# Will this change to a Trainium2 kernel pass its check?

The kernel runs 3 model parts in a row (fastc, vitl, phimoe) on the 8 cores of one Trainium2 chip. It is written with Tile and Bass and kept as a source tree under src/, which a build step joins into one file. The check builds it, runs it in the instruction-level simulator with the race detector on, and compares the outputs with a reference. The source before the change passes.

## The change

~~~diff
--- a/src/common/engines.py
+++ b/src/common/engines.py
@@ -16,9 +16,6 @@
                 self.seen[line] = n
     def now(self):
         return self.sem, self.n
-    def settle(self):
-        if self.n:
-            self.wait((self, self.n))
 class Done:
     def __init__(self):
         self.pe, self.act, self.dve, self.pool, self.more = [], [], [], [], {}
--- a/src/common/norms.py
+++ b/src/common/norms.py
@@ -6,9 +6,11 @@
         n = groups * self.parts * 6 * 4
         self.stats = m.arena.at(name + "_stats", [rows, groups, self.parts, 6], F32, offset)
         offset += (n + 31) // 32 * 32
-        self.mv = m.arena.at(name + "_mv", [rows, groups, 2], F32, offset)
-        self.rstd = m.arena.at(name + "_rstd", [rows, groups], F32, offset + 32)
+        self.mv = m.arena.at(name + "_mv", [128, groups, 2], F32, offset)
+        self.rstd = m.arena.at(name + "_rstd", [128, groups], F32, offset + 32)
         self.xn = m.arena.at(name + "_xn", [rows, groups, width], BF16, offset + 64)
+    def clear(self, m):
+        return m.pool.did(m.nc.gpsimd.memset(self.mv[:, :, :], 1.0))
 def normalize(m, x, s, eps, ready=(None, None)):
     nc, dve, pool = m.nc, m.dve, m.pool
     w = s.width // s.parts
@@ -18,17 +20,16 @@
             dve.wait(ready[g][c] if isinstance(ready[g], list) else ready[g])
             t = dve.did(nc.vector.bn_stats(out=s.stats[:, g, c, :], in_=x[:, g, c * w : (c + 1) * w]))
         dve.wait(t)
-        dve.wait(dve.did(nc.vector.bn_aggr(out=s.mv[:, g, :], in_=s.stats[:, g, :, :])))
-        var.append(dve.did(nc.vector.tensor_scalar(s.mv[:, g, 1:2], s.mv[:, g, 1:2], eps, None, ALU.add)))
+        dve.wait(dve.did(nc.vector.bn_aggr(out=s.mv[0 : s.rows, g, :], in_=s.stats[:, g, :, :])))
+        var.append(dve.did(nc.vector.tensor_scalar(s.mv[0 : s.rows, g, 1:2], s.mv[0 : s.rows, g, 1:2], eps, None, ALU.add)))
     root = []
     for g in range(s.groups):
         pool.wait(var[g])
-        pool.settle()
-        root.append(pool.did(nc.gpsimd.tensor_tensor(s.rstd[:, g : g + 1], s.mv[:, g, 1:2], m.const.half[0 : s.rows, 0:1], ALU.pow)))
+        root.append(pool.did(nc.gpsimd.tensor_tensor(s.rstd[:, g : g + 1], s.mv[:, g, 1:2], m.const.half[:, 0:1], ALU.pow)))
     out = []
     for g in range(s.groups):
         dve.wait(root[g])
-        out.append(dve.did(nc.vector.tensor_scalar(s.xn[:, g, :], x[:, g, :], s.mv[:, g, 0:1], s.rstd[:, g : g + 1], ALU.subtract, ALU.mult)))
+        out.append(dve.did(nc.vector.tensor_scalar(s.xn[:, g, :], x[:, g, :], s.mv[0 : s.rows, g, 0:1], s.rstd[0 : s.rows, g : g + 1], ALU.subtract, ALU.mult)))
     return out
 def turn(m, s, out, banks, xn, gain=None, bias=None, func=ACT.Identity):
     nc, pe = m.nc, m.pe
--- a/src/common/stream.py
+++ b/src/common/stream.py
@@ -1,8 +1,11 @@
-from src.common.engines import section
+from src.common.engines import section, whole
 from src.common.names import BF16
 SLOT = 16384
 RING = 8
 RING_AT = 61440
+def hold(m, tensors):
+    if tensors:
+        m.nc.sync.keepalive_nop([m.nc.sync.lower_ap(whole(t)) for t in tensors])
 class Stream:
     def __init__(self, m):
         self.m, self.loads = m, {}
@@ -14,9 +17,11 @@
         return self.m.arena.at(name, [128, k, n], BF16, RING_AT + (slot % RING) * SLOT + inner)
     def load(self, name, slot, tensor, moves):
         self.loads.setdefault(slot, []).append((name, tensor, moves))
-    def start(self, *slots):
+    def start(self, *slots, behind=()):
         with section(self.m, "load") as done:
+            hold(self.m, behind)
             self.emit(done, *slots)
+            next(iter(done.more.values())).extend(behind)
     def emit(self, done, *slots):
         for s in slots:
             for name, tensor, moves in self.loads.pop(s):
--- a/src/fastc/ffn.py
+++ b/src/fastc/ffn.py
@@ -7,8 +7,8 @@
     cols, rows = HIDDEN // len(up), 16 // len(down)
     key = "b_" + tag + "down"
     with section(m, "ffn_" + tag) as done:
+        xn = normalize(m, x, s, EPS)
         meanwhile.before()
-        xn = normalize(m, x, s, EPS)
         hT = turn(m, s, f.hT, (6, 7), xn, lambda k: f.cols("g_" + tag, k), lambda k: f.cols("b_" + tag, k))
         meanwhile.emit()
         banks, hid = Banks(m, (0, 1, 2, 3)), []
--- a/src/fastc/final.py
+++ b/src/fastc/final.py
@@ -28,11 +28,9 @@
         done.act = [f.hT, m.arena.pairs[3]]
         done.dve = [f.x, f.y0, s.stats, s.mv, s.rstd, s.xn, f.hT, *f.bc.values(), v.bias, v.bv2, v.cols.cols, m.arena.pairs[1], m.arena.pairs[3]]
         done.pool = [s.rstd, s.mv, m.const.half]
-def to_next(m, f, v, y0_all):
+def to_next(m, f, v):
+    everyone(m, [to_all(v.c_all[:, :, :].rearrange("p k (r t) -> p k r t", t=OWN), f.hT[:, :, HALO : HALO + OWN], "R p k t -> S p k R t")])
+def to_rows(m, f, y0_all):
     rows = y0_all[:, :].rearrange("(r g p) f -> g r p f", g=2, p=80)
-    everyone(m, [
-        to_all(v.c_all[:, :, :].rearrange("p k (r t) -> p k r t", t=OWN), f.hT[:, :, HALO : HALO + OWN], "R p k t -> S p k R t"),
-        to_all(rows[0], f.y0[HALO:ROWS, 0, :], "R p f -> S R p f"),
-        to_all(rows[1], f.y0[0:80, 1, :], "R p f -> S R p f"),
-    ])
+    everyone(m, [to_all(rows[0], f.y0[HALO:ROWS, 0, :], "R p f -> S R p f"), to_all(rows[1], f.y0[0:80, 1, :], "R p f -> S R p f")])
 
--- a/src/fastc/start.py
+++ b/src/fastc/start.py
@@ -1,5 +1,6 @@
 from src.common.engines import section
 from src.common.names import ACT, ALU
+from src.common.stream import hold
 from src.fastc.config import HALO, OWN, ROWS, TAPS
 def load_by_core(m, f, done):
     nc, x, edge = m.nc, m.ins["fastc_x"], m.tc.alloc_semaphore("in_edges")
@@ -13,63 +14,61 @@
     table = nc.inline_tensor(m.np.array([[r > 0, r < 7] for r in range(8)], dtype="float32"), name="fc_edges")
     q.dma_start(out=f.mask[:, :], in_=table[m.ds(pid, 1), :].to_broadcast([128, 2])).then_inc(edge, 16)
     done.more.update({(in_x, 64): [f.xin], (edge, 16): [f.mask]})
-def load_rest(m, f, v, h, done, stream):
+def load_rest(m, f, done, stream):
     q, i = m.nc.sync, m.ins
-    in_rows, in_angles, in_out = (m.tc.alloc_semaphore("in_" + k) for k in ("rows", "angles", "out_rows"))
-    stream.emit(done, 0)
+    in_rows, in_angles = (m.tc.alloc_semaphore("in_" + k) for k in ("rows", "angles"))
     f.early.load(m, done, q)
-    stream.emit(done, 1)
+    stream.emit(done, 0, 1)
     for k in f.row_at:
         q.dma_start(out=f.row(k), in_=i["fastc_" + k][0:512].unsqueeze(0)).then_inc(in_rows, 16)
     r = f.late.n - 8
     f.late.load(m, done, q, [(f.late.rows[r : r + 8, 64 * c : 64 * c + 64], i["fastc_b_" + k].rearrange("(h e) -> h e", e=64)) for c, k in enumerate("qk")])
     for j, k in enumerate(("fastc_cos", "fastc_sin")):
         q.dma_start(out=f.angles[:, j, :, :], in_=i[k].rearrange("(g p) n -> p g n", p=80)).then_inc(in_angles, 16)
-    stream.emit(done, 2)
-    for k, t in f.bc.items():
-        q.dma_start(out=t[:, :], in_=i["fastc_" + k].unsqueeze(0).to_broadcast([ROWS, 512])).then_inc(in_out, 16)
-    stream.emit(done, 3, 4, 5, 6, 7)
-    v.load(m, done)
-    h.load(m, done)
-    done.more.update({(in_rows, 16 * len(f.row_at)): [f.rows], (in_angles, 32): [f.angles], (in_out, 32): list(f.bc.values())})
-def start(m, f, v, h, stream):
-    nc, pe, act, pool = m.nc, m.pe, m.act, m.pool
+    stream.emit(done, 2, 3)
+    done.more.update({(in_rows, 16 * len(f.row_at)): [f.rows], (in_angles, 32): [f.angles]})
+def load_small(m, f, v, h):
+    with section(m, "load_small") as done:
+        hold(m, (f.mix_got,))
+        in_out, q = m.tc.alloc_semaphore("in_out_rows"), m.nc.sync
+        for k, t in f.bc.items():
+            q.dma_start(out=t[:, :], in_=m.ins["fastc_" + k].unsqueeze(0).to_broadcast([ROWS, 512])).then_inc(in_out, 16)
+        done.more[(in_out, 32)] = [*f.bc.values(), f.mix_got]
+        v.load(m, done)
+        h.load(m, done)
+def start(m, f, stream):
+    nc, pe, act, dve, pool = m.nc, m.pe, m.act, m.dve, m.pool
     with section(m, "first_loads") as done:
         load_by_core(m, f, done)
-        load_rest(m, f, v, h, done, stream)
+        load_rest(m, f, done, stream)
     with section(m, "start") as done:
         ident, consts = m.const.make(m)
         g = nc.gpsimd
-        pool.did(g.memset(f.rot[:, :], 0.0))
+        f.norm.clear(m)
         pool.did(g.memset(f.V[:, :, 64:65], 1.0))
-        pool.settle()
-        pool.did(g.memset(f.qT[64:128, :], 0.0))
-        pool.did(g.memset(f.kT[64:128, :], 0.0))
-        pool.settle()
-        pool.did(g.memset(f.qT[0:64, 0:HALO], 0.0))
-        pool.did(g.memset(f.qT[0:64, HALO + 1280 :], 0.0))
-        pool.did(g.memset(f.kT[64:65, :], 1.0))
+        pool.did(g.memset(f.qT[:, :], 0.0))
+        pool.wait(consts)
+        pool.did(g.tensor_scalar(f.kT[:, :], m.const.ones[:, 0:1].to_broadcast([128, 1280]), m.const.ident[:, 64:65], None, ALU.mult))
+        dve.did(nc.vector.memset(f.rot[:, :], 0.0))
+        dve.wait(consts, (dve, 1))
         for a in (0, 64):
-            pool.settle()
-            pool.did(g.tensor_copy(out=f.rot[a : a + 32, a + 32 : a + 64], in_=m.const.ident[a : a + 32, a : a + 32]))
-            pool.settle()
-            pool.did(g.tensor_copy(out=f.rot[a + 32 : a + 64, a : a + 32], in_=m.const.minus[a + 32 : a + 64, a + 32 : a + 64]))
+            dve.did(nc.vector.tensor_copy(out=f.rot[a : a + 32, a + 32 : a + 64], in_=m.const.ident[a : a + 32, a : a + 32]))
+            dve.did(nc.vector.tensor_copy(out=f.rot[a + 32 : a + 64, a : a + 32], in_=m.const.minus[a + 32 : a + 64, a + 32 : a + 64]))
         act.wait(consts)
         act.did(nc.scalar.activation(out=f.rinv[:, 0:1], in_=m.const.half[0:ROWS, 0:1], func=ACT.Silu))
-        pe.wait(ident)
-        for c, bank, scaled in ((f.early, 7, ()), (f.taps, 5, (("taps", 0, 36, 0.5),))):
-            c.turn(m, bank, scaled)
-        done.pe = [f.early.rows, f.taps.rows, m.const.ident, m.arena.pairs[2], m.arena.pairs[3]]
         done.act = [m.const.half, f.rinv]
-        done.dve = [f.early.cols, f.taps.cols, m.arena.pairs[2], m.arena.pairs[3]]
-        done.pool = [m.const.ident, m.const.minus, m.const.ones, m.const.half, f.rot, f.qT, f.kT, f.V]
+        done.dve = [m.const.ident, m.const.minus, f.rot]
+        done.pool = [m.const.ident, m.const.minus, m.const.ones, m.const.half, f.qT, f.kT, f.V, f.norm.mv]
 class Meanwhile:
     def __init__(self, m, f):
         self.m, self.f = m, f
     def before(self):
-        pass
+        m, f = self.m, self.f
+        ticks = [c.turn(m, bank, scaled) for c, bank, scaled in ((f.early, 5, ()), (f.taps, 4, (("taps", 0, 36, 0.5),)))]
+        m.act.wait(ticks[0])
+        m.dve.wait(ticks[1])
     def emit(self):
-        m, f, nc, dve, pool = self.m, self.f, self.m.nc, self.m.dve, self.m.pool
+        m, f, nc, dve = self.m, self.f, self.m.nc, self.m.dve
         for k in range(4):
             for j in range(TAPS):
                 dve.did(nc.vector.tensor_scalar(f.diag[:, k, j, :], m.const.ident[:, :], f.taps("taps", 4 * j + k), None, ALU.mult))
@@ -77,9 +76,9 @@
             dve.did(nc.vector.tensor_copy(out=f.wqk[:, :, :, c, :], in_=w[:, :, :].rearrange("p k (h c) -> p k h c", c=64)))
         for j in range(2):
             for g in range(2):
-                pool.did(nc.gpsimd.tensor_copy(out=f.trig[:, j, g, :, :], in_=f.angles[:, j, g, :].unsqueeze(1).to_broadcast([80, 4, 32])))
+                dve.did(nc.vector.tensor_copy(out=f.trig[:, j, g, :, :], in_=f.angles[:, j, g, :].unsqueeze(1).to_broadcast([80, 4, 32])))
     def last(self, done):
         f = self.f
-        done.dve += [f.diag, f.taps.cols, self.m.const.ident, f.wqk, f.wq, f.wk]
-        done.pool += [f.trig, f.angles]
+        done.pe += [f.early.rows, f.taps.rows]
+        done.dve += [f.diag, f.taps.cols, self.m.const.ident, f.wqk, f.wq, f.wk, f.trig, f.angles]
 
--- a/src/phimoe/prepare.py
+++ b/src/phimoe/prepare.py
@@ -1,27 +1,24 @@
 from src.common.engines import section
 from src.common.names import ALU
 from src.phimoe.config import OWN
-def constants(m, h):
+def constants(m, v, h):
     nc, pe, dve, pool, c = m.nc, m.pe, m.dve, m.pool, m.const
-    g, r = nc.gpsimd, h.cols.n - 2
+    g, r = nc.vector, h.cols.n - 2
     cos, sin = h.cols.cols[:, r : r + 1], h.cols.cols[:, r + 1 : r + 2]
     turned = h.cols.turn(m, 5)
-    pool.did(g.tensor_copy(out=h.ident32[:, :], in_=c.ident[:, :]))
-    pool.settle()
+    pool.did(nc.gpsimd.tensor_copy(out=h.ident32[:, :], in_=c.ident[:, :]))
+    v.norm.clear(m)
     for j in range(4):
-        tiles = pool.did(g.tensor_copy(out=h.tiles16[:, j, :], in_=c.ident[0:OWN, 0:OWN]))
-    pool.wait(turned)
-    pool.settle()
-    pool.did(g.tensor_scalar(h.rot[:, :], c.ident[:, :], cos, None, ALU.mult))
-    pool.settle()
-    pool.did(g.tensor_scalar(h.rot[0:64, 64:128], c.ident[0:64, 0:64], sin[0:64, :], None, ALU.mult))
-    pool.settle()
-    pool.did(g.tensor_scalar(h.rot[64:128, 0:64], c.minus[64:128, 64:128], sin[64:128, :], None, ALU.mult))
+        tiles = dve.did(g.tensor_copy(out=h.tiles16[:, j, :], in_=c.ident[0:OWN, 0:OWN]))
+    dve.wait(turned)
+    dve.wait(dve.did(g.tensor_scalar(h.rot[:, :], c.ident[:, :], cos, None, ALU.mult)))
+    dve.did(g.tensor_scalar(h.rot[0:64, 64:128], c.ident[0:64, 0:64], sin[0:64, :], None, ALU.mult))
+    dve.did(g.tensor_scalar(h.rot[64:128, 0:64], c.minus[64:128, 64:128], sin[64:128, :], None, ALU.mult))
     ps = m.arena.bank(4)[0:64, 0:OWN]
     pe.wait(tiles)
     dve.wait(pe.did(nc.tensor.matmul(ps, lhsT=h.tiles16[:, :, :].rearrange("b h c -> b (h c)"), rhs=c.ident[0:OWN, 0:OWN], start=True, stop=True)))
     dve.did(nc.vector.tensor_scalar(h.mask[:, :], ps, 1.0, 1e30, ALU.subtract, ALU.mult))
-def prepare(m, h):
+def prepare(m, v, h):
     nc, pe = m.nc, m.pe
     with section(m, "ph_prepare") as done:
         for j in range(4):
@@ -31,9 +28,9 @@
             line.wait(pe.did(t))
             out = h.keys[:, 4 * j : 4 * j + 4, :, :].rearrange("p b t k -> p (b t k)")
             line.did(nc.scalar.copy(out=out, in_=ps) if line is m.act else nc.vector.tensor_copy(out=out, in_=ps))
-        constants(m, h)
+        constants(m, v, h)
         done.pe = [h.keys, h.cols.rows, h.tiles16, m.const.ident, *m.arena.pairs[0:3]]
         done.act = [h.keys, m.arena.pairs[0]]
-        done.dve = [h.keys, h.cols.cols, h.mask, m.arena.pairs[1], m.arena.pairs[2]]
-        done.pool = [h.ident32, h.rot, h.tiles16, h.cols.cols, m.const.ident, m.const.minus]
+        done.dve = [h.keys, h.cols.cols, h.mask, h.rot, h.tiles16, m.const.ident, m.const.minus, m.arena.pairs[1], m.arena.pairs[2]]
+        done.pool = [h.ident32, v.norm.mv, m.const.ident]
 
--- a/src/schedule.py
+++ b/src/schedule.py
@@ -3,9 +3,9 @@
 from src.fastc import attend as fc_attend
 from src.fastc.conv import conv
 from src.fastc.ffn import ffn
-from src.fastc.final import final, to_next
+from src.fastc.final import final, to_next, to_rows
 from src.fastc.qkv import qkv, to_heads
-from src.fastc.start import Meanwhile, start
+from src.fastc.start import Meanwhile, load_small, start
 from src.fastc.state import Fastc
 from src.phimoe import attend as ph_attend
 from src.phimoe.leave import leave
@@ -23,29 +23,32 @@
     y1_all = nc.dram_tensor("y1_all", [1024, 1024], BF16)
     stream = Stream(m)
     f, v, h = Fastc(m, stream), Vitl(m, stream), Phimoe(m, stream)
-    start(m, f, v, h, stream)
+    start(m, f, stream)
     ffn(m, f, f.xin, "f1", f.f1up, f.f1down, Meanwhile(m, f))
-    stream.start(8, 9)
     qkv(m, f)
     to_heads(m, f)
+    stream.start(4, 5, 6, behind=(f.kT,))
     fc_attend.attend(m, f)
     fc_attend.to_owners(m, f)
+    load_small(m, f, v, h)
+    stream.start(7, 8, 9, behind=(f.mix_got,))
     conv(m, f)
     stream.start(10, 11)
     ffn(m, f, f.x, "f2", f.f2up, f.f2down, Fold(m, v))
-    stream.start(12, 13)
     final(m, f, v)
-    to_next(m, f, v, y0_all)
-    prepare(m, h)
-    nc.sync.dma_start(out=outs[0][:, :], in_=y0_all[:, :])
+    to_next(m, f, v)
+    prepare(m, v, h)
+    stream.start(12, 13, behind=(v.c_all,))
+    to_rows(m, f, y0_all)
     enter(m, v)
     stream.start(14)
     v.load_late(m, y0_all)
+    nc.sync.dma_start(out=outs[0][:, :], in_=y0_all[:, :])
     vl_attend.attend(m, v)
     vl_attend.to_owners(m, v)
     project(m, v)
     stream.start(15)
-    mlp(m, v)
+    mlp(m, v, h.norm)
     stream.start(16, 17)
     ph_enter(m, v, h, y1_all)
     nc.sync.dma_start(out=outs[1][:, :], in_=y1_all[:, :])
--- a/src/vitl/fold.py
+++ b/src/vitl/fold.py
@@ -13,19 +13,16 @@
             t = dve.did(nc.vector.scalar_tensor_tensor(v.folded[:, k, :], v.raw[:, 4 + k, :], c("g_a", 4 + k), v.low[:, :], ALU.mult, ALU.add))
         a = c.at["b_a"]
         dve.did(nc.vector.tensor_copy(out=v.ba16[:, :], in_=c.cols[:, a : a + 8]))
-        pool.settle()
-        for t in (v.qT, v.kT):
-            pool.did(nc.gpsimd.memset(t[64:128, :, :], 0.0))
-        pool.settle()
-        pool.did(nc.gpsimd.memset(v.V[:, :, :, 64:65], 1.0))
-        pool.settle()
-        pool.did(nc.gpsimd.memset(v.kT[64:65, :, :], 1.0))
+        g = nc.gpsimd
+        pool.did(g.memset(v.qT[:, :, :], 0.0))
+        pool.did(g.tensor_scalar(v.kT[:, :, :], m.const.ones[:, 0:1].unsqueeze(2).to_broadcast([128, 2, 1024]), m.const.ident[:, 64:65], None, ALU.mult))
+        pool.did(g.memset(v.V[:, :, :, 64:65], 1.0))
     def last(self, done):
         v = self.v
         done.pe += [v.cols.rows]
         done.act += [v.cols.cols, self.m.arena.pairs[2]]
         done.dve += [v.low, v.raw, v.folded, v.cols.cols, v.ba16]
-        done.pool += [v.qT, v.kT, v.V]
+        done.pool += [v.qT, v.kT, v.V, self.m.const.ones, self.m.const.ident]
 def fold_bias(m, v):
     nc, pe, dve, c = m.nc, m.pe, m.dve, v.cols
     ps = m.arena.bank(2)
--- a/src/vitl/mlp.py
+++ b/src/vitl/mlp.py
@@ -38,9 +38,10 @@
         done.act = [v.mixT, v.hT, v.cols.cols, m.arena.pairs[3]]
         done.dve = [v.mixT, v.hT, v.cols.cols, v.x, v.xr, s.stats, s.mv, s.rstd, s.xn, m.arena.pairs[2], m.arena.pairs[3]]
         done.pool = [s.rstd, s.mv, m.const.half, v.cols.cols, v.x, v.xb, v.b_down]
-def mlp(m, v):
+def mlp(m, v, next_norm):
     nc, pe, act, dve = m.nc, m.pe, m.act, m.dve
     with section(m, "vl_mlp") as done:
+        next_norm.clear(m)
         banks, hid = Banks(m, (0, 1, 2, 3)), []
         for t in range(32):
             b = banks.take()
@@ -63,4 +64,5 @@
         done.pe = [v.up[3], *v.down, v.hT, v.hid, *m.arena.pairs[0:3]]
         done.act = [v.hid, v.cols.cols, m.arena.pairs[0], m.arena.pairs[1]]
         done.dve = [v.y1, v.xb, m.arena.pairs[2]]
+        done.pool = [next_norm.mv]
 
~~~

## Review

The diff removes settle from the engine class, adds hold and behind to Stream.start, and widens mv and rstd to 128 partitions. What do section, wait, did and whole do in src/common/engines.py, where the first hunk lies?

~~~text
$ cat -n src/common/engines.py | sed -n '1,80p'
1	from contextlib import contextmanager
2	class Line:
3	    def __init__(self, sem, engine):
4	        self.engine, self.sem, self.n, self.seen = engine, sem, 0, {}
5	    def did(self, ins):
6	        ins.then_inc(self.sem, 1)
7	        self.n += 1
8	        return self, self.n
9	    def wait(self, *ticks):
10	        for tick in ticks:
11	            if tick is None:
12	                continue
13	            line, n = tick
14	            if self.seen.get(line, 0) < n:
15	                self.engine.wait_ge(line.sem, n)
16	                self.seen[line] = n
17	    def now(self):
18	        return self.sem, self.n
19	    def settle(self):
20	        if self.n:
21	            self.wait((self, self.n))
22	class Done:
23	    def __init__(self):
24	        self.pe, self.act, self.dve, self.pool, self.more = [], [], [], [], {}
25	@contextmanager
26	def section(m, name):
27	    lines = {"pe": m.pe, "act": m.act, "dve": m.dve, "pool": m.pool}
28	    for line in lines.values():
29	        line.n, line.seen = 0, {}
30	    done, table = Done(), {}
31	    with m.tc.tile_critical(name=name, done=table):
32	        yield done
33	        for key, line in lines.items():
34	            tensors = getattr(done, key)
35	            assert line.n > 0 or not tensors, (name, key)
36	            if line.n:
37	                table[(line.sem, line.n)] = [whole(t) for t in tensors]
38	        for key, tensors in done.more.items():
39	            table[key] = [whole(t) for t in tensors]
40	def whole(t):
41	    return t[(slice(None),) * len(t.shape)]
42	class Banks:
43	    def __init__(self, m, banks):
44	        self.m, self.banks, self.turn, self.free = m, banks, 0, {}
45	    def take(self):
46	        b = self.banks[self.turn % len(self.banks)]
47	        self.turn += 1
48	        self.m.pe.wait(self.free.get(b))
49	        return b
50	    def give(self, b, tick):
51	        self.free[b] = tick
~~~

Those lines show that each section restarts the counts at 0 and lists tiles per final count, and that wait skips what was already seen. The diff uses f.norm, f.mix_got, f.bc, f.kT and f.row_at from Fastc. Where does src/fastc/state.py, imported in src/schedule.py, place them?

~~~text
$ cat -n src/fastc/state.py | sed -n '1,75p'
1	from src.common.columns import Columns
2	from src.common.names import BF16, F32
3	from src.common.norms import NormScratch
4	from src.fastc.config import BCAST, BROW, COLS, DIAG, GROUPS, HALO, HT, MASK, MIX, NORM, OWN, ROWS, S, TAPS, TRIG, WINDOW, X
5	KEYS_EARLY = ["g_f1", "b_f1", "b_f1up"]
6	KEYS = ["g_a", "b_a", "g_c", "b_c", "b_pw1", "g_dw", "b_dw", "g_f2", "b_f2", "b_f2up"]
7	ROW_KEYS = ["b_f1down", "b_v", "b_o", "b_pw1", "b_pw2", "b_f2down"]
8	class Fastc:
9	    def __init__(self, m, stream):
10	        at, i = m.arena.at, m.ins
11	        v = lambda k: i["fastc_" + k]
12	        self.early = Columns(m, "fc_early", [(k, v(k)) for k in KEYS_EARLY], COLS)
13	        self.late = Columns(m, "fc", [(k, v(k)) for k in KEYS], COLS + 384, spare=8)
14	        self.taps = Columns(m, "fc_taps", [("taps", v("taps").rearrange("j f -> (j f)"))], COLS + 1024)
15	        self.rows = at("fc_rows", [128, 2, 512], BF16, BROW)
16	        self.row_at = {k: (32 * (j % 4), j // 4) for j, k in enumerate(ROW_KEYS)}
17	        self.bc = {k: at("fc_bc_" + k, [ROWS, 512], BF16, BCAST + 1024 * j) for j, k in enumerate(["g_out", "b_out"])}
18	        self.x = at("fc_x", [ROWS, GROUPS, 512], F32, X)
19	        self.norm = NormScratch(m, "fc_n", ROWS, GROUPS, 512, NORM)
20	        self.hT = at("fc_hT", [128, 4, WINDOW], BF16, HT)
21	        self.diag = at("fc_diag", [128, 4, TAPS, 128], BF16, DIAG)
22	        self.angles = at("fc_angles", [80, 2, 2, 32], BF16, BCAST + 3072)
23	        self.trig = at("fc_trig", [80, 2, 2, 4, 32], BF16, BCAST + 2048)
24	        self.trigT = at("fc_trigT", [128, 2, OWN], BF16, TRIG)
25	        self.rot = at("fc_rot", [128, 128], BF16, TRIG + 640)
26	        self.mask = at("fc_mask", [128, 2], F32, MASK)
27	        self.xin = at("fc_xin", [ROWS, GROUPS, 512], BF16, S)
28	        self.hid = at("fc_hid", [128, 16, WINDOW], BF16, S + 2048)
29	        self.raw = at("fc_raw", [128, 8, OWN], BF16, S)
30	        self.straight = at("fc_straight", [128, 2, 2 * OWN], BF16, S + 2560)
31	        self.turned = at("fc_turned", [128, 2, 2 * OWN], BF16, S + 3840)
32	        self.wqk = at("fc_wqk", [128, 4, 8, 2, 64], BF16, S + 8192)
33	        self.qk = at("fc_qk", [128, 8, OWN], BF16, S + 16384)
34	        self.va = at("fc_va", [128, 8, 64], BF16, S + 18944)
35	        self.vb = at("fc_vb", [32, 8, 64], BF16, S + 19968)
36	        self.qT = at("fc_qT", [128, HALO + 1280 + HALO], BF16, S + 20992)
37	        self.kT = at("fc_kT", [128, 1280], BF16, S + 23584)
38	        self.V = at("fc_V", [128, 10, 66], BF16, S + 26144)
39	        self.rest = at("fc_rest", [128, 2, 128], BF16, S + 27488)
40	        self.PT = [at(f"fc_PT{j}", [128, 10 * WINDOW + 48], BF16, S + 3456 * j) for j in range(2)]
41	        self.part = at("fc_part", [128, 10, 2], F32, S + 28000)
42	        self.top = at("fc_top", [128, 10], BF16, S + 28096)
43	        self.rinv = at("fc_rinv", [ROWS, 4], F32, S + 28128)
44	        self.mix_send = at("fc_mix_send", [ROWS, 8, GROUPS, 64], BF16, MIX)
45	        self.mix_got = at("fc_mix_got", [ROWS, GROUPS, 512], BF16, MIX + 2048)
46	        self.gate = at("fc_gate", [128, 4, WINDOW], F32, S)
47	        self.u = at("fc_u", [128, 4, 224], BF16, S + 2688)
48	        self.y0 = at("fc_y0", [ROWS, GROUPS, 512], BF16, S + 8192)
49	        add = stream.add
50	        self.f1up = [add(f"f1up{j}", 0, 4096 * j, v("w_f1up")[:, 512 * j : 512 * j + 512]) for j in range(4)]
51	        self.f1down = [add("f1down", 1, 0, v("w_f1down"))]
52	        self.wq, self.wk, self.wv, self.wo = (add("fc_w" + c, 2, 4096 * j, v("w_" + c)) for j, c in enumerate("qkvo"))
53	        self.pw1, self.pw2 = add("pw1", 3, 0, v("w_pw1")), add("pw2", 3, 8192, v("w_pw2"))
54	        self.f2up = [add(f"f2up{j}", 4, 8192 * j, v("w_f2up")[:, 1024 * j : 1024 * j + 1024]) for j in range(2)]
55	        self.f2down = [add("f2down", 5, 0, v("w_f2down"))]
56	    def cols(self, key, k=0):
57	        return (self.early if key in KEYS_EARLY else self.late)(key, k)
58	    def qk_bias(self, h):
59	        c = self.late.n - 8 + h
60	        return self.late.cols[:, c : c + 1]
61	    def row(self, key):
62	        p, c = self.row_at[key]
63	        return self.rows[p : p + 1, c, :]
64	    def one(self, m, key, n=ROWS):
65	        p, _ = self.row_at[key]
66	        return m.const.ones[p : p + 1, 0:n]
~~~

Fastc places its norm scratch, which holds mv and rstd, from NORM on, mix_got at MIX+2048, qT at S+20992 and kT at S+23584, and the first use of hid is at S+2048. The diff moves normalize ahead of meanwhile.before, which now turns columns through banks 5 and 4. Does ffn use or release these banks, the column tiles and the identity?

~~~text
$ cat -n src/fastc/ffn.py | sed -n '1,60p'
1	from src.common.engines import Banks, section
2	from src.common.names import ACT, ALU
3	from src.common.norms import normalize, turn
4	from src.fastc.config import EPS, GROUPS, HIDDEN, ROWS, WINDOW
5	def ffn(m, f, x, tag, up, down, meanwhile):
6	    nc, pe, act, dve, s = m.nc, m.pe, m.act, m.dve, f.norm
7	    cols, rows = HIDDEN // len(up), 16 // len(down)
8	    key = "b_" + tag + "down"
9	    with section(m, "ffn_" + tag) as done:
10	        meanwhile.before()
11	        xn = normalize(m, x, s, EPS)
12	        hT = turn(m, s, f.hT, (6, 7), xn, lambda k: f.cols("g_" + tag, k), lambda k: f.cols("b_" + tag, k))
13	        meanwhile.emit()
14	        banks, hid = Banks(m, (0, 1, 2, 3)), []
15	        for t in range(16):
16	            b = banks.take()
17	            ps, w, c = m.arena.bank(b)[:, 0:WINDOW], up[t * 128 // cols], t * 128 % cols
18	            for k in range(4):
19	                pe.wait(hT[k // 2])
20	                last = nc.tensor.matmul(ps, lhsT=w[:, k, c : c + 128], rhs=f.hT[:, k, :], start=k == 0, stop=k == 3)
21	            act.wait(pe.did(last))
22	            hid.append(act.did(nc.scalar.activation(out=f.hid[:, t, :], in_=ps, func=ACT.Silu, bias=f.cols(f"b_{tag}up", t))))
23	            banks.give(b, hid[t])
24	        for g in range(GROUPS):
25	            ps = m.arena.bank(4 + g)[0:ROWS, :]
26	            nc.tensor.matmul(ps, lhsT=f.one(m, key), rhs=f.row(key), start=True, stop=False)
27	            for k in range(16):
28	                pe.wait(hid[k])
29	                last = nc.tensor.matmul(ps, lhsT=f.hid[:, k, g * ROWS : (g + 1) * ROWS], rhs=down[k // rows][:, k % rows, :], start=False, stop=k == 15)
30	            dve.wait(pe.did(last))
31	            dve.did(nc.vector.scalar_tensor_tensor(f.x[:, g, :], ps, 0.5, x[:, g, :], ALU.mult, ALU.add))
32	        cols = (f.early if tag == "f1" else f.late).cols
33	        done.pe = [*up, *down, f.rows, m.const.ident, m.const.ones, f.hid, f.hT, s.xn, *m.arena.pairs]
34	        done.act = [cols, m.arena.pairs[0], m.arena.pairs[1], m.arena.pairs[3], f.hT, f.hid]
35	        done.dve = [f.x, s.stats, s.mv, s.rstd, s.xn, f.hT, cols, m.arena.pairs[2], m.arena.pairs[3]] + [x] * (x is not f.x)
36	        done.pool = [s.rstd, s.mv, m.const.half]
37	        meanwhile.last(done)
~~~

The hunk at src/common/engines.py removes settle, and several hunks drop its callers; the lines printed so far do not show the other callers. Which lines in src use settle, and which use two of the functions whose signatures or order change, ticks from turn, and the tiles at NORM and MIX?

~~~text
$ grep -rnE 'settle\(|constants\(|to_next|NormScratch|\bNORM\b|\bMIX\b|\.turn\(m|\.clear\(|half\b|_AT\b|^[A-Z0-9_, ]+ = ' src
src/main.py:3:EIGHT, HEADS = ("core_a", "core_b", "hbm"), ("core_a", "core_b")
src/vitl/config.py:1:TOKENS, WIDTH, HIDDEN, HEADS = 1024, 1024, 4096, 16
src/vitl/config.py:2:FIRST = 256
src/vitl/config.py:3:OWN = 128
src/vitl/config.py:4:EPS = 1e-5
src/vitl/config.py:5:SLOPE = 1.702
src/vitl/config.py:6:COLS, SMALL = 208896, 209920
src/vitl/config.py:7:PT, Y1, V, MIX_SEND, MIX_GOT, MIXT, XR, B_O, X1, QT, KT, C_ALL = (
src/vitl/config.py:9:HID = 2048
src/vitl/config.py:10:XB, B_DOWN, NORM, HT = 31744, 35840, 37888, 40064 + 32
src/vitl/mlp.py:40:        done.pool = [s.rstd, s.mv, m.const.half, v.cols.cols, v.x, v.xb, v.b_down]
src/vitl/state.py:4:from src.common.norms import NormScratch
src/vitl/state.py:5:from src.common.stream import RING_AT, SLOT
src/vitl/state.py:6:from src.vitl.config import (B_DOWN, B_O, C_ALL, COLS, HID, HT, KT, MIX_GOT, MIX_SEND, MIXT, NORM, OWN, PT, QT, SMALL,
src/vitl/state.py:32:        self.norm = NormScratch(m, "vl_n", 128, 1, 1024, NORM)
src/vitl/state.py:37:        self.low = at("vl_low", [128, 384], F32, RING_AT + 6 * SLOT + 9216)
src/vitl/plan.py:1:ORDER = "mmm r ee m e e" + "m r v e e m v e e" * 6 + "r v e e v e e  v v"
src/vitl/fold.py:16:        pool.settle()
src/vitl/fold.py:19:        pool.settle()
src/vitl/fold.py:21:        pool.settle()
src/schedule.py:6:from src.fastc.final import final, to_next
src/schedule.py:38:    to_next(m, f, v, y0_all)
src/common/arena.py:2:SLAB_BYTES = 212_000
src/common/arena.py:3:BANK = 512
src/common/engines.py:19:    def settle(self):
src/common/stream.py:3:SLOT = 16384
src/common/stream.py:4:RING = 8
src/common/stream.py:5:RING_AT = 61440
src/common/stream.py:14:        return self.m.arena.at(name, [128, k, n], BF16, RING_AT + (slot % RING) * SLOT + inner)
src/common/names.py:2:BF16 = mybir.dt.bfloat16
src/common/names.py:3:F32 = mybir.dt.float32
src/common/names.py:4:ACT = mybir.ActivationFunctionType
src/common/names.py:5:ALU = mybir.AluOpType
src/common/names.py:6:AXIS_X = mybir.AxisListType.X
src/common/names.py:7:EVERYONE = [list(range(8))]
src/common/consts.py:8:        self.half = at("half", [128, 8], F32, offset + 1536)
src/common/consts.py:14:        pool.did(g.memset(self.half[:, :], -0.5))
src/common/norms.py:2:class NormScratch:
src/common/norms.py:26:        pool.settle()
src/common/norms.py:27:        root.append(pool.did(nc.gpsimd.tensor_tensor(s.rstd[:, g : g + 1], s.mv[:, g, 1:2], m.const.half[0 : s.rows, 0:1], ALU.pow)))
(100 lines in all)
~~~

ffn puts the down matmuls in banks 4 and 5 and waits on hT first; the settle calls listed in src/vitl/fold.py and src/common/norms.py are among the lines the diff removes, and the list is cut. The new clear in prepare writes the vitl mv before to_rows reads y0. Which offsets do the config files give NORM, S and the neighbours?

~~~text
$ grep -rnE '^.' src/fastc/config.py
1:TOKENS, WIDTH, HIDDEN, HEADS = 1280, 512, 2048, 8
2:OWN, HALO = 160, 4
3:ROWS, GROUPS = 84, 2
4:WINDOW = ROWS * GROUPS
5:EPS = 1e-5
6:TAPS = 9
7:COLS, BROW, BCAST, X, MIX, NORM, HT, DIAG, TRIG, MASK, S = 2048, 4096, 6144, 9856, 13952, 18048, 20224, 21568, 30784, 32704, 32768
~~~

The vitl norm is at 37888 with 64 bytes of statistics likely ahead of mv. The same question on the side of vitl: which tile sizes and offsets in src/vitl/config.py may share the bytes of fc tiles that are still live when the clear runs?

~~~text
$ grep -rnE '^.' src/vitl/config.py
1:TOKENS, WIDTH, HIDDEN, HEADS = 1024, 1024, 4096, 16
2:FIRST = 256
3:OWN = 128
4:EPS = 1e-5
5:SLOPE = 1.702
6:COLS, SMALL = 208896, 209920
7:PT, Y1, V, MIX_SEND, MIX_GOT, MIXT, XR, B_O, X1, QT, KT, C_ALL = (
8:    2048, 10240, 13952, 18432, 20480, 22528, 24576, 25600, 27648, 43008, 47104, 51200)
9:HID = 2048
10:XB, B_DOWN, NORM, HT = 31744, 35840, 37888, 40064 + 32
~~~

The diff places memsets of mv tiles that span 128 partitions in earlier sections than the normalize that reads them. How does src/common/arena.py, found by the grep for offsets, map tiles on shared bytes, and does the release of one tile wait for another?

~~~text
$ cat -n src/common/arena.py | sed -n '1,60p'
1	from src.common.names import BF16, F32
2	SLAB_BYTES = 212_000
3	BANK = 512
4	class Arena:
5	    def __init__(self, nc):
6	        self.nc = nc
7	        self.base = (nc.sbuf_base + 31) // 32 * 32
8	        self.slab = nc.alloc_sbuf_tensor("slab", [128, SLAB_BYTES // 4], F32)
9	        self.pairs = [nc.alloc_psum_tensor(f"banks{2 * i}{2 * i + 1}", [128, 2, BANK], F32) for i in range(4)]
10	    def at(self, name, shape, dtype, offset):
11	        size = 4 if dtype == F32 else 2
12	        for n in shape[1:]:
13	            size *= n
14	        assert offset % 32 == 0 and offset + size <= SLAB_BYTES, (name, offset, size)
15	        return self.nc.alloc_sbuf_tensor_at(name, shape, dtype, offset=self.base + offset)
16	    def bank(self, i):
17	        return self.pairs[i // 2][:, i % 2, :]
18	    def bank16(self, i):
19	        return self.bank(i).bitcast(BF16)
~~~

The arena keeps fixed bytes. Fc mv lies near 18112 and vitl mv near 37952, inside fc_hid (34816 up to 40192, as 16 * 168 * 2 = 5376), whose last writer is ffn_f2 before prepare. The moved column turns still need their order: which engine evacuates, and what tick does turn return?

~~~text
$ cat -n src/common/columns.py | sed -n '1,60p'
1	from src.common.names import BF16, F32
2	class Columns:
3	    def __init__(self, m, name, vectors, offset, spare=0):
4	        self.at, rows = {}, 0
5	        for key, v in vectors:
6	            self.at[key] = rows
7	            rows += v.shape[0] // 128
8	        rows += spare
9	        assert rows <= 128
10	        self.name, self.vectors, self.n = name, vectors, rows
11	        self.rows = m.arena.at(name + "_rows", [rows, 128], BF16, offset)
12	        self.cols = m.arena.at(name + "_cols", [128, rows], F32, offset + 256)
13	    def load(self, m, done, queue, more=()):
14	        moves = [(self.rows[self.at[k] : self.at[k] + v.shape[0] // 128, :], v.rearrange("(k p) -> k p", p=128)) for k, v in self.vectors]
15	        sem = m.tc.alloc_semaphore("in_" + self.name)
16	        for out, src in [*moves, *more]:
17	            queue.dma_start(out=out, in_=src).then_inc(sem, 16)
18	        done.more[(sem, 16 * (len(moves) + len(more)))] = [self.rows]
19	    def turn(self, m, bank, scaled=(), line=None):
20	        out = m.arena.bank16(bank)[:, 0 : self.n]
21	        t = m.pe.did(m.nc.tensor.transpose(out, self.rows[:, :], m.const.ident[0 : self.n, 0 : self.n]))
22	        if line is m.act:
23	            m.act.wait(t)
24	            return m.act.did(m.nc.scalar.copy(out=self.cols[:, :], in_=out))
25	        m.dve.wait(t)
26	        t = m.dve.did(m.nc.vector.tensor_copy(out=self.cols[:, :], in_=out))
27	        for key, k, n, factor in scaled:
28	            m.dve.wait(t)
29	            c = self.cols[:, self.at[key] + k : self.at[key] + k + n]
30	            t = m.dve.did(m.nc.vector.tensor_scalar(c, c, factor, None, m.alu.mult))
31	        return t
32	    def __call__(self, key, k=0):
33	        c = self.at[key] + k
34	        return self.cols[:, c : c + 1]
~~~

Whether the fc mv rows 84 to 127 keep their 1.0 between start and final turns on vitl tiles near 18112; V starts at 13952. The fold hunk also now writes all rows of qT and kT. Which shapes and offsets does src/vitl/state.py give these and the loads that load_small moves?

~~~text
$ cat -n src/vitl/state.py | sed -n '8,67p'
8	class Vitl:
9	    def __init__(self, m, stream):
10	        at, i = m.arena.at, m.ins
11	        keys = ["g_a", "b_a", "g_m", "b_m", "b_up", "b_q", "b_k"]
12	        self.cols = Columns(m, "vl", [(k, i["vitl_" + k]) for k in keys], COLS)
13	        self.ba16 = at("vl_ba16", [128, 8], BF16, SMALL)
14	        self.bias = at("vl_bias", [128, 2], F32, SMALL + 32)
15	        self.bv = at("vl_bv", [1, 128], BF16, SMALL + 64)
16	        self.bv2 = at("vl_bv2", [1, 128], BF16, SMALL + 320)
17	        self.top = at("vl_top", [128, 16], BF16, COLS + 608)
18	        self.rinv = at("vl_rinv", [128, 4], F32, COLS + 640)
19	        self.c_all = at("vl_c_all", [128, 4, 1280], BF16, C_ALL)
20	        self.qT = at("vl_qT", [128, 2, 1024], BF16, QT)
21	        self.kT = at("vl_kT", [128, 2, 1024], BF16, KT)
22	        self.V = at("vl_V", [128, 8, 2, 66], BF16, V)
23	        self.PT = [at(f"vl_PT{j}", [128, 8, 256], BF16, PT + 4096 * j) for j in range(2)]
24	        self.mix_send = at("vl_mix_send", [128, 8, 2, 64], BF16, MIX_SEND)
25	        self.mix_got = at("vl_mix_got", [128, 8, 128], BF16, MIX_GOT)
26	        self.mixT = at("vl_mixT", [128, 8, 128], BF16, MIXT)
27	        self.xr = at("vl_xr", [128, 512], BF16, XR)
28	        self.b_o = at("vl_b_o", [1, 1024], BF16, B_O)
29	        self.b_down = at("vl_b_down", [128, 1024], BF16, B_DOWN)
30	        self.x = at("vl_x", [128, 1, 1024], F32, X1)
31	        self.xb = at("vl_xb", [128, 1024], F32, XB)
32	        self.norm = NormScratch(m, "vl_n", 128, 1, 1024, NORM)
33	        self.hT = at("vl_hT", [128, 8, 128], BF16, HT)
34	        self.hid = at("vl_hid", [128, 32, 128], BF16, HID)
35	        self.y1 = at("vl_y1", [128, 1024], BF16, Y1)
36	        self.raw, self.folded = (stream.place(n, 6, b, k, 384) for n, b, k in (("vl_raw", 0, 8), ("vl_folded", 6144, 4)))
37	        self.low = at("vl_low", [128, 384], F32, RING_AT + 6 * SLOT + 9216)
38	        stream.load("vl_raw", 6, self.raw, [(self.raw[:, :, 128 * j : 128 * j + 128], i["vitl_w_" + k].rearrange("(k p) n -> p k n", p=128))
39	                                            for j, k in enumerate("qkv")])
40	        self.wo = stream.add("vl_wo", 7, 0, i["vitl_w_o"])
41	        self.up = [stream.add(f"vl_up{j}", 8 + j, 0, i["vitl_w_up"][:, j * 1024 : (j + 1) * 1024]) for j in range(4)]
42	        self.down = [stream.add(f"vl_down{j}", 12 + j, 0, i["vitl_w_down"][j * 1024 : (j + 1) * 1024, :]) for j in range(4)]
43	    def load(self, m, done):
44	        self.cols.load(m, done, m.nc.sync)
45	        in_bv = m.tc.alloc_semaphore("in_vl_bv")
46	        m.nc.sync.dma_start(out=self.bv[:, :], in_=m.ins["vitl_b_v"].unsqueeze(0)).then_inc(in_bv, 16)
47	        done.more[(in_bv, 16)] = [self.bv]
48	    def load_late(self, m, y0_all):
49	        q, i, in_b, in_xr = m.nc.sync, m.ins, m.tc.alloc_semaphore("in_vl_b"), m.tc.alloc_semaphore("in_xr")
50	        with section(m, "vl_load_late") as done:
51	            self.load_late_in(q, i, in_b, in_xr, done, m, y0_all)
52	    def load_late_in(self, q, i, in_b, in_xr, done, m, y0_all):
53	        q.dma_start(out=self.b_o[:, :], in_=i["vitl_b_o"].unsqueeze(0)).then_inc(in_b, 16)
54	        q.dma_start(out=self.b_down[:, :], in_=i["vitl_b_down"].unsqueeze(0).to_broadcast([128, 1024])).then_inc(in_b, 16)
55	        q.dma_start(out=self.xr[:, :], in_=y0_all[m.ds(m.pid * OWN + 256, OWN), :]).then_inc(in_xr, 16)
56	        done.more.update({(in_b, 32): [self.b_o, self.b_down], (in_xr, 16): [self.xr, y0_all]})
~~~

The mlp hunk clears the mv of h.norm while vitl tiles are in use; those lines did not yet show its bytes. Which offsets and shapes does the phimoe code give its tiles, and which of them meet bytes of fc_x, hid, xb or y1?

~~~text
$ grep -rnE 'at\(|NormScratch|Columns\(|^[A-Z_, ]+ = |^    [0-9]+|add\(|def load|dma_start' src/phimoe
src/phimoe/config.py:1:ROWS, WIDTH = 32, 2048
src/phimoe/config.py:2:OWN = 16
src/phimoe/config.py:3:EPS = 1e-6
src/phimoe/config.py:4:SCALE = 0.088388348
src/phimoe/config.py:6:SMALL, X_ALL = 12288, 18432
src/phimoe/state.py:3:from src.common.norms import NormScratch
src/phimoe/state.py:9:        self.cols = Columns(m, "ph", [(k, i["phimoe_" + k]) for k in ("g_a", "b_a")], COLS, spare=2)
src/phimoe/state.py:10:        self.ident32 = at("ident32", [128, 128], F32, IDENT32)
src/phimoe/state.py:11:        self.mask = at("ph_mask", [64, OWN], F32, MASK)
src/phimoe/state.py:12:        self.tiles16 = at("ph_tiles16", [OWN, 4, OWN], BF16, MASK + 64)
src/phimoe/state.py:13:        self.rot = at("ph_rot", [128, 128], BF16, MASK + 192)
src/phimoe/state.py:15:        self.keys, self.values = (at("ph_" + n, [128, OWN, 2, 128], BF16, fixed + b) for n, b in (("keys", 0), ("values", 8192)))
src/phimoe/state.py:16:        self.x_all = at("ph_x_all", [ROWS, 8, 1024], BF16, X_ALL)
src/phimoe/state.py:17:        self.norm = NormScratch(m, "ph_n", ROWS, 1, 1024, NORM)
src/phimoe/state.py:35:        self.mix_all = at("ph_mix_all", [128, 8, 64], BF16, MIX_ALL)
src/phimoe/state.py:36:        self.mixT = at("ph_mixT", [128, 16, ROWS], BF16, MIX_ORD)
src/phimoe/state.py:37:        self.y2 = at("ph_y2", [ROWS, 256], BF16, Y2)
src/phimoe/state.py:38:        self.y2_all = at("ph_y2_all", [ROWS, 2048], BF16, Y2_ALL)
src/phimoe/state.py:39:        self.wq = stream.add("ph_wq", 16, 0, i["phimoe_w_q"])
src/phimoe/state.py:40:        self.wk, self.wv, self.wo = (stream.add("ph_w" + c, 17, b, i["phimoe_w_" + c]) for c, b in (("k", 0), ("v", 4096), ("o", 8192)))
src/phimoe/state.py:46:        return self.m_at(name, shape, dtype, at)
src/phimoe/state.py:47:    def load(self, m, done):
src/phimoe/state.py:52:                q.dma_start(out=t[:, b : b + 8, :, :], in_=i[k][b : b + 8, 0, :, :].rearrange("b (t p) e -> p b t e", p=128)).then_inc(sem, 16)
~~~

Columns evacuates on dve by default; the later wait for ticks[1] covers ticks[0] on that line. vl_V ends at 13952 + 8 * 2 * 66 * 2 = 16064, below fc mv. For phimoe the grep gave SMALL 12288 and rows 32 but not NORM. Which bytes does the phimoe mv take, with 128 rows now instead of 32?

~~~text
$ cat -n src/phimoe/config.py | sed -n '1,30p'
1	ROWS, WIDTH = 32, 2048
2	OWN = 16
3	EPS = 1e-6
4	SCALE = 0.088388348
5	COLS, IDENT32, MASK = 210496, 210944, 211456
6	SMALL, X_ALL = 12288, 18432
7	MIX_ALL, MIX_ORD, Y2, Y2_ALL, NORM = 34816, 35840, 36864, 43008, 47104
~~~

Phimoe NORM is 47104, the bytes of vl_kT up to 51200, which attend uses before mlp clears the mv. The rewritten start section counts the memset of fc_rot as tick 1 of dve, and waits on consts for ones, ident and minus. Does make in src/common/consts.py run on pool without dve, and which writes does each returned tick cover?

~~~text
$ cat -n src/common/consts.py | sed -n '1,40p'
1	from src.common.names import ALU, BF16, F32
2	class Consts:
3	    def __init__(self, m, offset):
4	        at = m.arena.at
5	        self.ident = at("ident", [128, 128], BF16, offset)
6	        self.minus = at("minus", [128, 128], BF16, offset + 256)
7	        self.ones = at("ones", [128, 512], BF16, offset + 512)
8	        self.half = at("half", [128, 8], F32, offset + 1536)
9	    def make(self, m):
10	        g, pool = m.nc.gpsimd, m.pool
11	        pool.wait(pool.did(g.memset(self.ident[:, :], 0.0)))
12	        first = pool.did(g.affine_select(out=self.ident[:, :], in_=self.ident[:, :], compare_op=ALU.not_equal, fill=1.0, base=0,
13	                                         pattern=[[-1, 128]], channel_multiplier=1))
14	        pool.did(g.memset(self.half[:, :], -0.5))
15	        pool.wait(first)
16	        pool.did(g.memset(self.ones[:, :], 1.0))
17	        return first, pool.did(g.tensor_scalar(self.minus[:, :], self.ident[:, :], -1.0, None, ALU.mult))
~~~

The last read shows that make is pool work alone, and its second tick comes after ident, ones and minus, so tick 1 of dve is the memset of fc_rot. Still open: the operand type of the BF16 scalar in tensor_scalar, the library meaning of keepalive_nop, and the phimoe tiles not printed. What does the check report on the changed kernel?

## Verdict

1. The change removes settle, widens mv and rstd to 128 rows, clears mv early, and moves column turns, fills and loads.
2. The widened pow reads mv rows that only the clear writes. Fc mv is at 18112 (18048 + 64, if parts is 1). vl_V ends at 16064 and fc_mix_got at 18048, so neither overlaps.
3. The heaviest risk is vl mv, near 37952, inside fc_hid (34816 to 40192). The ffn section writes and reads fc_hid, and ffn_f2 precedes prepare, where the clear stands. fc_y0 starts at 40960, so delaying to_rows leaves it intact.
4. Phimoe mv is near 47168, in vl_kT (47104 to 51200); schedule.py runs vl_attend before mlp. Phimoe tiles not printed stay open.
5. Columns.turn evacuates on dve by default. act waits for ticks[0]; the dve wait for ticks[1] covers both. The down matmuls in banks 4 and 5 wait for hT and hid, which follow those copies.
6. In start, consts.make uses pool alone and consts follows ident, ones and minus. dve tick 1 is the fc_rot memset, which dve waits for before the copies. In prepare the full rot write is waited for before its sub-blocks.
7. Loads behind kT, mix_got and c_all stand after their producers in schedule.py, so a cycle is unlikely; keepalive_nop was not read. The BF16 scalar operand is also open. The likely outcome is a pass.

Forecast: passes.

## The check

~~~text
tile_stack_fastc_vitl_phimoe.py: 34 modules, 1292 lines
Relative error of output 0 in the simulator: 4.113e-03
Relative error of output 1 in the simulator: 4.798e-03
Relative error of output 2 in the simulator: 5.647e-03
1 passed
~~~

## What the pass rests on

The check passed, so the open points of scalar type and queue order did no harm. The changed pow reads 128 rows of the fc mv while statistics fill 84. Does the kernel fail with a read of unwritten bytes when the early clear of these rows is taken out, along with its entry in done.pool?

The clear of f.norm.mv in src/fastc/start.py is the writer seen for rows 84 to 127 of fc mv, since bn_aggr and the eps addition in src/common/norms.py now write rows 0 to 83. The widened pow on pool reads all 128 rows. Without the clear, the first normalize of ffn_f1 should read SBUF bytes never written through fc_n_mv, and the simulator should stop there with an uninitialized read. Vitl has 128 rows and does not depend on its clear; phimoe has its own clear in mlp.

~~~diff
--- a/src/fastc/start.py
+++ b/src/fastc/start.py
@@ -44,7 +44,6 @@
     with section(m, "start") as done:
         ident, consts = m.const.make(m)
         g = nc.gpsimd
-        f.norm.clear(m)
         pool.did(g.memset(f.V[:, :, 64:65], 1.0))
         pool.did(g.memset(f.qT[:, :], 0.0))
         pool.wait(consts)
@@ -58,7 +57,7 @@
         act.did(nc.scalar.activation(out=f.rinv[:, 0:1], in_=m.const.half[0:ROWS, 0:1], func=ACT.Silu))
         done.act = [m.const.half, f.rinv]
         done.dve = [m.const.ident, m.const.minus, f.rot]
-        done.pool = [m.const.ident, m.const.minus, m.const.ones, m.const.half, f.qT, f.kT, f.V, f.norm.mv]
+        done.pool = [m.const.ident, m.const.minus, m.const.ones, m.const.half, f.qT, f.kT, f.V]
 class Meanwhile:
     def __init__(self, m, f):
         self.m, self.f = m, f
~~~

Bad read: the build succeeds, and the simulator stops in common_norms__normalize, reporting partially uninitialized bytes of fc_n_mv.

~~~text
tile_stack_fastc_vitl_phimoe.py: 34 modules, 1291 lines
E   concourse.bass_interp.WorkerFailure: Worker process crashed during simulation: 1 (exit code 1), 2 (exit code 1), 3 (exit code 1), 4 (exit code 1), 5 (exit code 1), 6 (exit code 1), 7 (exit code 1), 8 (exit code 1)
E   Worker 1 raised RuntimeError: Attempt to read data for sbuf tensor timed_kernel/fc_n_mv_113 (id: 22) accessed memory that's partially uninitialized [len(self.mem_ids) = 144]
E   caused by RuntimeError: in instruction I-338: OpDebugInfo(OpDebugInfoData { op_name: None, tensorizer_id: None, filename: Some("tile_stack_fastc_vitl_phimoe.py"), lineno: Some(175), bass_funcname: Some("common_norms__normalize"), kernel_name: Some("test_tile_stack_fastc_vitl_phimoe:timed_kernel"), 
E   (The other workers' errors are in this exception's `raised`, and on stderr.)
1 failed
~~~

## Why

In src/common/norms.py the changed pow on gpsimd reads s.mv over 128 partitions, while bn_aggr and the eps addition write only s.rows of them, 84 for fastc. The clear of f.norm.mv in src/fastc/start.py fills the tile with 1.0 beforehand. With that clear and its done.pool entry removed, all 8 workers crashed, and worker 1 reported a partially uninitialized read of fc_n_mv in common_norms__normalize; with them, the check passed. The runs do not isolate the clears for vitl and phimoe, the moved loads or the removal of settle.

In these runs, normalize held where each mv row that the pow read had been written through mv, by the statistics alone before the change or by the statistics and the clear after it, and failed where the fastc clear was missing.

Read before the verdict: src/common/engines.py:1-80, src/fastc/state.py:1-75, src/fastc/ffn.py:1-60, src/common/arena.py:1-60, src/common/columns.py:1-60, src/vitl/state.py:8-67, src/phimoe/config.py:1-30, src/common/consts.py:1-40.
